# Will this change to a Trainium2 kernel pass its check?

The kernel runs 3 model parts in a row (gte, moonl, ernie) on the 8 cores of one Trainium2 chip. It is written with Tile and Bass and kept as a source tree under src/, which a build step joins into one file. The check builds it, runs it in the instruction-level simulator with the race detector on, and compares the outputs with a reference. The source before the change passes.

## The change

~~~diff
--- a/src/moonl/first.py
+++ b/src/moonl/first.py
@@ -63,38 +63,40 @@
     pe.wait_ge(s.fh, 1)
     pe.wait_ge(s.xf1, 3 * GOT)
     half(k, m.mwg, 4)
+def pe_up(k):
+    half(k, k.m.mwu, 5)
 def pe(k):
     pe, m, s = k.nc.tensor, k.m, k.s
-    half(k, m.mwu, 5)
-    side.pe_squares(k)
     pe.wait_ge(s.fa, 2)
     out = k.bank.f32(6, 8 * COLS).rearrange("p (m c) -> p m c", m=8)
     for f in range(len(HIDDEN)):
         for i in range(8):
             last = pe.matmul(out[:, i], m.mwd[:, f, i * 128 : i * 128 + 128], m.fhid[:, f, :], start=f == 0 and i == 0, stop=f == len(HIDDEN) - 1 and i == 7)
-        k.fill(1)
     last.then_inc(s.fd, 1)
-    k.fill(26)
+    side.pe_mean(k)
+    side.pe_squares(k)
+    k.fill(32)
     side.pe_rows(k)
 def act(k):
     act, m, s = k.nc.scalar, k.m, k.s
     act.preload_act_table(CFG.FUNC)
-    side.act_squares(k)
     act.wait_ge(s.fg, 1)
     act.activation(m.fact[:], k.bank.f32(4, len(HIDDEN) * COLS), CFG.FUNC).then_inc(s.fa, 1)
     act.preload_act_table_set(TABLES)
-    side.act_rstd(k)
-def dve(k):
+def dve_hidden(k):
     dve, m, s = k.nc.vector, k.m, k.s
     dve.wait_ge(s.fg, 2)
     dve.wait_ge(s.fa, 1)
     dve.tensor_tensor(m.fhid[:].rearrange("p f c -> p (f c)"), m.fact[:], k.bank.f32(5, len(HIDDEN) * COLS), op=ALU.mult).then_inc(s.fa, 1)
+def dve(k):
+    dve, m, s = k.nc.vector, k.m, k.s
     dve.wait_ge(s.fd, 1)
     dve.tensor_copy(m.fpart[:].rearrange("p b (m n) -> p b m n", m=8), down(k)).then_inc(s.fp, 1)
     for j, x in enumerate((0, 1)):
         b = SLOT.index(x)
         dve.tensor_tensor(columns(m.fu[:, j]), columns(residual(k)[:, b]), down(k)[:, b], op=ALU.add).then_inc(s.fs, 1)
     flat = lambda ap: ap.rearrange("p j n -> p (j n)")
+    side.dve_center(k)
     side.dve_out(k)
     for x in range(1, 4):
         dve.wait_ge(s.fs, x + 1)
--- a/src/moonl/oproj.py
+++ b/src/moonl/oproj.py
@@ -1,4 +1,4 @@
-from src.common import exchange, warm
+from src.common import exchange
 from src.common.consts import col
 from src.common.exchange import GOT
 from src.common.isa import ALU, cast
@@ -23,21 +23,21 @@
     for r in range(8):
         last = pe.transpose(k.bank.bf(6, 512)[:, 64 * r : 64 * r + 64], m.mixR[:, r, :], k.c.id[:64, :64])
     last.then_inc(s.mtd, 1)
-    warm.keep(k, 2, 1)
+    first.pe_gate(k)
     pe.wait_ge(s.mtd, 4)
     for j in range(8):
         for r in range(8):
             last = pe.matmul(out(k)[:, j, :], m.mwo[:, r, j * 128 : j * 128 + 128], m.mixT[:, r, :], start=r == 0, stop=r == 7)
     last.then_inc(s.op, 1)
-    first.pe_gate(k)
+    first.pe_up(k)
     rms_pe(k, 2, 2, m.sq2[:], k.bank.f32(1, 64), range(8))
-    side.pe_mean(k)
 def act(k):
     m, s = k.m, k.s
     first.act_norm(k)
     keys.act(k, keys.LATE)
     k.nc.scalar.wait_ge(s.mtd, 3)
     k.nc.scalar.copy(m.mixT[:].rearrange("p r n -> p (r n)"), k.bank.bf(6, 512)).then_inc(s.mtd, 1)
+    first.act(k)
     k.nc.scalar.wait_ge(s.rx, 2)
     rms_act(k, 2, 2, m.x2[:], m.sq2[:], m.rs2[:], k.bank.f32(1, 64), 8, k.c.eps[:, 1:2])
 def dve(k):
@@ -52,8 +52,8 @@
         dve.tensor_tensor(m.x2[:, a : b + 1], out(k)[:, a : b + 1], x(k, a, b), op=ALU.add).then_inc(s.rx, 1)
     dve.wait_ge(s.rx, 2)
     dve.tensor_tensor(m.xg2[:], m.x2[:], cast(col(k, "moonl_g_m"), 64), op=ALU.mult).then_inc(s.ng, 1)
+    first.dve_hidden(k)
     rms_dve(k, 2, 2, m.xg2[:], m.rs2[:], m.h2[:, 0])
-    side.dve_center(k)
 def pool(k):
     first.pool_send(k)
     k.nc.gpsimd.wait_ge(k.s.no, H2)
--- a/src/schedule.py
+++ b/src/schedule.py
@@ -39,9 +39,9 @@
     items += [gate(s.s_x1, 3 * SENT)] + out_w + gate_up[:3]
     items += [gate(s.s_part, 3 * SENT), gate(s.gt, 4)] + gate_up[3:] + keys[:3]
     items += [gate(s.s_lat, 4 * SENT), gate(s.up, 4)] + keys[3:] + [gate(s.mz, 1)] + down_w + e_loads.key_value_w(k)
-    items += [gate(s.vp, 4)] + values[:3] + [gate(s.s_mmix, SENT)] + e_keys.gates(gate, s, 8) + queries[:2]
-    items += [gate(s.s_h2, 3 * SENT)] + e_keys.gates(gate, s, len(e_keys.GROUPS)) + queries[2:]
-    last = [gate(s.s_f2, 4 * SENT)] + values[3:] + e_loads.out_w(k)
+    items += [gate(s.vp, 4)] + values[:3] + [gate(s.s_mmix, SENT), gate(s.fh, 1)] + e_keys.gates(gate, s, 8) + queries[:2]
+    items += e_keys.gates(gate, s, len(e_keys.GROUPS)) + queries[2:]
+    last = [gate(s.s_h2, 3 * SENT), gate(s.s_f2, 4 * SENT)] + values[3:] + e_loads.out_w(k)
     return items, last + e_loads.gate_w(k) + e_loads.up_w(k) + e_loads.down_w(k)
 def sp(k):
     nc, s = k.nc, k.s
@@ -140,7 +140,8 @@
     m_ahead.act_exp(k)
     attention.act(k, k.ma)
     m_oproj.act(k)
-    m_first.act(k)
+    g_side.act_squares(k)
+    g_side.act_rstd(k)
     e_qkv.act(k)
     m_mlp.act_up(k, (0,))
     e_attn.act(k)
~~~

## Review

The change reorders the PE, activation and vector work in first.py and oproj.py of moonl, and moves DMA gates in schedule.py. The first question is what the unchanged first.py holds: which semaphores, banks and tiles do its functions use?

~~~text
$ cat -n src/moonl/first.py | sed -n '1,80p'
1	from src.common import exchange
2	from src.common.consts import col
3	from src.common.exchange import GOT
4	from src.common.isa import ALU, BF, F32, cast, spread
5	from src.common.norms import TABLES, rms_act, rms_pe
6	from src.common.stream import landed
7	from src.ernie import keys
8	from src.gte import side
9	from src.moonl.config import CFG, FIRST, HIDDEN
10	from src.moonl.inp import x
11	SLOT = (1, 0, 2, 3)
12	OWN = SLOT.index(0)
13	N = 8 * FIRST
14	COLS = len(SLOT) * FIRST
15	def normed(k):
16	    return k.m.hF[:, :, 0 : N // 2].bitcast(BF).rearrange("p b (t n) -> p b t n", t=8)
17	def residual(k):
18	    return k.m.hF[:, :, N // 2 : N // 2 + N]
19	def down(k):
20	    return k.bank.f32(6, 8 * COLS).rearrange("p (m b n) -> p b m n", m=8, b=len(SLOT))
21	def columns(ap):
22	    return ap.rearrange("p (t n) -> p t n", t=8)
23	def own(k):
24	    return columns(residual(k)[:, OWN])
25	def dve_residual(k, out):
26	    dve = k.nc.vector
27	    dve.wait_ge(k.s.fw, 5)
28	    for a, b in ((0, 6), (6, 8)):
29	        dve.tensor_tensor(own(k)[:, a:b], out[:, a:b, 0:FIRST], x(k, a, b - 1)[:, :, 0:FIRST], op=ALU.add).then_inc(k.s.fx, 1)
30	def act_norm(k):
31	    act, m, s = k.nc.scalar, k.m, k.s
32	    act.wait_ge(s.fx, 2)
33	    rms_act(k, 2, 1, own(k), columns(m.fsq[:]), m.frs[:], k.bank.f32(3, FIRST, at=480), 8, k.c.eps[:, 1:2])
34	def pe_squares(k):
35	    rms_pe(k, 2, 1, columns(k.m.fsq[:]), k.bank.f32(3, FIRST, at=480), range(8))
36	def dve_norm(k):
37	    dve, m, s = k.nc.vector, k.m, k.s
38	    dve.wait_ge(s.fx, 2)
39	    dve.tensor_tensor(columns(m.fxg[:]), own(k), cast(col(k, "moonl_g_m"), FIRST), op=ALU.mult).then_inc(s.ng, 1)
40	    dve.wait_ge(s.ng, 4)
41	    dve.wait_ge(s.nr, 4)
42	    dve.tensor_tensor(normed(k)[:, OWN], columns(m.fxg[:]), spread(m.frs[:], 1, 8), op=ALU.mult).then_inc(s.fh, 1)
43	def pool_send(k):
44	    m, s = k.m, k.s
45	    k.nc.gpsimd.wait_ge(s.fh, 1)
46	    exchange.to_die(k, [(x, m.hF[:, SLOT.index(x)], m.hF[:, OWN], s.xf1) for x in range(1, 4)], s.sent)
47	def pool_clear(k):
48	    k.nc.gpsimd.wait_ge(k.s.op, 1)
49	    k.nc.gpsimd.memset(k.m.mwd[:, 5], 0.0).then_inc(k.s.mz, 1)
50	    k.nc.gpsimd.memset(k.m.land1[:].bitcast(F32), 0.0).then_inc(k.s.mz, 1)
51	def half(k, w, b):
52	    out = k.bank.f32(b, len(HIDDEN) * COLS).rearrange("p (f b n) -> p f b n", f=len(HIDDEN), b=len(SLOT))
53	    for f, first in enumerate(HIDDEN):
54	        for t in range(8):
55	            last = k.nc.tensor.matmul(out[:, f], w[:, t, first : first + 128], normed(k)[:, :, t, :], start=t == 0, stop=t == 7)
56	    last.then_inc(k.s.fg, 1)
57	def pe_gate(k):
58	    pe, m, s = k.nc.tensor, k.m, k.s
59	    for name in ("mwg", "mwu", "mwd"):
60	        landed(k, pe, name)
61	    pe.wait_ge(s.kev_a, len(keys.ON_ACT))
62	    pe.wait_ge(s.kev_d, len(keys.ON_DVE))
63	    pe.wait_ge(s.fh, 1)
64	    pe.wait_ge(s.xf1, 3 * GOT)
65	    half(k, m.mwg, 4)
66	def pe(k):
67	    pe, m, s = k.nc.tensor, k.m, k.s
68	    half(k, m.mwu, 5)
69	    side.pe_squares(k)
70	    pe.wait_ge(s.fa, 2)
71	    out = k.bank.f32(6, 8 * COLS).rearrange("p (m c) -> p m c", m=8)
72	    for f in range(len(HIDDEN)):
73	        for i in range(8):
74	            last = pe.matmul(out[:, i], m.mwd[:, f, i * 128 : i * 128 + 128], m.fhid[:, f, :], start=f == 0 and i == 0, stop=f == len(HIDDEN) - 1 and i == 7)
75	        k.fill(1)
76	    last.then_inc(s.fd, 1)
77	    k.fill(26)
78	    side.pe_rows(k)
79	def act(k):
80	    act, m, s = k.nc.scalar, k.m, k.s
~~~

first.py lines 17-76 show the semaphores fx, nr, ng, fh, fg, fa, fd and the banks 3 to 6. Lines 47-50 make pool_clear wait for op before it raises mz, and pe_gate at lines 59-64 waits for mwd to land. A first hazard is a circle of op, mz and mwd, because pe_gate now stands ahead of the op increment. What do lines 79 onward add for act and dve?

~~~text
$ cat -n src/moonl/first.py | sed -n '79,140p'
79	def act(k):
80	    act, m, s = k.nc.scalar, k.m, k.s
81	    act.preload_act_table(CFG.FUNC)
82	    side.act_squares(k)
83	    act.wait_ge(s.fg, 1)
84	    act.activation(m.fact[:], k.bank.f32(4, len(HIDDEN) * COLS), CFG.FUNC).then_inc(s.fa, 1)
85	    act.preload_act_table_set(TABLES)
86	    side.act_rstd(k)
87	def dve(k):
88	    dve, m, s = k.nc.vector, k.m, k.s
89	    dve.wait_ge(s.fg, 2)
90	    dve.wait_ge(s.fa, 1)
91	    dve.tensor_tensor(m.fhid[:].rearrange("p f c -> p (f c)"), m.fact[:], k.bank.f32(5, len(HIDDEN) * COLS), op=ALU.mult).then_inc(s.fa, 1)
92	    dve.wait_ge(s.fd, 1)
93	    dve.tensor_copy(m.fpart[:].rearrange("p b (m n) -> p b m n", m=8), down(k)).then_inc(s.fp, 1)
94	    for j, x in enumerate((0, 1)):
95	        b = SLOT.index(x)
96	        dve.tensor_tensor(columns(m.fu[:, j]), columns(residual(k)[:, b]), down(k)[:, b], op=ALU.add).then_inc(s.fs, 1)
97	    flat = lambda ap: ap.rearrange("p j n -> p (j n)")
98	    side.dve_out(k)
99	    for x in range(1, 4):
100	        dve.wait_ge(s.fs, x + 1)
101	        dve.wait_ge((s.xp3_1, s.xp3_2, s.xp3_3)[x - 1], 2 * GOT if x == 3 else GOT)
102	        out = k.e.x6[:].rearrange("p j t n -> p (j t n)") if x == 3 else flat(m.fu[:])
103	        dve.tensor_tensor(out, flat(m.fu[:]), flat(m.frecv[:, x - 1]), op=ALU.add).then_inc(s.y3 if x == 3 else s.fs, 1)
104	def pool(k):
105	    m, s = k.m, k.s
106	    k.nc.gpsimd.wait_ge(s.fp, 1)
107	    two, three = SLOT.index(2), SLOT.index(3)
108	    exchange.to_die(k, [(1, m.frecv[:, 0], m.fpart[:, 0:2], s.xp3_1), (2, m.frecv[:, 1], m.fpart[:, two : three + 1], s.xp3_2),
109	                        (3, m.frecv[:, 2, 0], m.fpart[:, three], s.xp3_3), (3, m.frecv[:, 2, 1], m.fpart[:, two], s.xp3_3)], s.s_f2)
110	    side.pool_rows(k)
~~~

The first.py lines do not yet show who loads mwd or in what queue position. The question for oproj.py is where pe_gate and the op increment stand before the change, and what pe_gate was placed behind there.

~~~text
$ cat -n src/moonl/oproj.py | sed -n '1,70p'
1	from src.common import exchange, warm
2	from src.common.consts import col
3	from src.common.exchange import GOT
4	from src.common.isa import ALU, cast
5	from src.common.norms import H2, rms_act, rms_dve, rms_pe
6	from src.common.stream import landed
7	from src.ernie import keys
8	from src.gte import side
9	from src.moonl import ahead, first
10	from src.moonl.inp import x
11	def out(k):
12	    return k.bank.f32(0, 512).rearrange("p (t n) -> p t n", t=8)
13	def pe(k):
14	    pe, m, s = k.nc.tensor, k.m, k.s
15	    landed(k, pe, "mwo")
16	    pe.wait_ge(s.dg, 16)
17	    pe.wait_ge(s.nm, 5)
18	    ahead.pe_out(k)
19	    keys.pe(k, keys.LATE[0:2])
20	    first.pe_squares(k)
21	    keys.pe(k, keys.LATE[2:])
22	    pe.wait_ge(s.xm, GOT)
23	    for r in range(8):
24	        last = pe.transpose(k.bank.bf(6, 512)[:, 64 * r : 64 * r + 64], m.mixR[:, r, :], k.c.id[:64, :64])
25	    last.then_inc(s.mtd, 1)
26	    warm.keep(k, 2, 1)
27	    pe.wait_ge(s.mtd, 4)
28	    for j in range(8):
29	        for r in range(8):
30	            last = pe.matmul(out(k)[:, j, :], m.mwo[:, r, j * 128 : j * 128 + 128], m.mixT[:, r, :], start=r == 0, stop=r == 7)
31	    last.then_inc(s.op, 1)
32	    first.pe_gate(k)
33	    rms_pe(k, 2, 2, m.sq2[:], k.bank.f32(1, 64), range(8))
34	    side.pe_mean(k)
35	def act(k):
36	    m, s = k.m, k.s
37	    first.act_norm(k)
38	    keys.act(k, keys.LATE)
39	    k.nc.scalar.wait_ge(s.mtd, 3)
40	    k.nc.scalar.copy(m.mixT[:].rearrange("p r n -> p (r n)"), k.bank.bf(6, 512)).then_inc(s.mtd, 1)
41	    k.nc.scalar.wait_ge(s.rx, 2)
42	    rms_act(k, 2, 2, m.x2[:], m.sq2[:], m.rs2[:], k.bank.f32(1, 64), 8, k.c.eps[:, 1:2])
43	def dve(k):
44	    dve, m, s = k.nc.vector, k.m, k.s
45	    first.dve_residual(k, ahead.out(k))
46	    keys.dve(k, keys.LATE[0:2])
47	    first.dve_norm(k)
48	    keys.dve(k, keys.LATE[2:])
49	    side.dve_total(k)
50	    dve.wait_ge(s.op, 2)
51	    for a, b in ((0, 5), (6, 7)):
52	        dve.tensor_tensor(m.x2[:, a : b + 1], out(k)[:, a : b + 1], x(k, a, b), op=ALU.add).then_inc(s.rx, 1)
53	    dve.wait_ge(s.rx, 2)
54	    dve.tensor_tensor(m.xg2[:], m.x2[:], cast(col(k, "moonl_g_m"), 64), op=ALU.mult).then_inc(s.ng, 1)
55	    rms_dve(k, 2, 2, m.xg2[:], m.rs2[:], m.h2[:, 0])
56	    side.dve_center(k)
57	def pool(k):
58	    first.pool_send(k)
59	    k.nc.gpsimd.wait_ge(k.s.no, H2)
60	    exchange.to_die(k, [(x, k.m.h2[:, x], k.m.h2[:, 0], k.s.xx2) for x in range(1, 4)], k.s.s_h2)
61	    side.pool_gain(k)
~~~

Whether mwd is loaded behind the gate on mz is still open from first.py. The question for schedule.py is which list holds down_w, what stands ahead of it in its queue, and in which order pool calls the moonl functions.

~~~text
$ cat -n src/schedule.py | sed -n '1,80p'
1	from types import SimpleNamespace
2	from src.common import arena, attention, consts, params, sems, stream
3	from src.common import exchange, fill, warm
4	from src.common.exchange import FIRST_GOT, SENT
5	from src.ernie import attn as e_attn
6	from src.ernie import keys as e_keys
7	from src.ernie import loads as e_loads
8	from src.ernie import mlp as e_mlp
9	from src.ernie import oproj as e_oproj
10	from src.ernie import plan as e_plan
11	from src.ernie import qkv as e_qkv
12	from src.gte import attn as g_attn
13	from src.gte import loads as g_loads
14	from src.gte import mlp as g_mlp
15	from src.gte import oproj as g_oproj
16	from src.gte import plan as g_plan
17	from src.gte import qkv as g_qkv
18	from src.gte import rows as g_rows
19	from src.gte import side as g_side
20	from src.gte import turn as g_turn
21	from src.moonl import ahead as m_ahead
22	from src.moonl import attn as m_attn
23	from src.moonl import first as m_first
24	from src.moonl import inp as m_inp
25	from src.moonl import lift as m_lift
26	from src.moonl import loads as m_loads
27	from src.moonl import mlp as m_mlp
28	from src.moonl import oproj as m_oproj
29	from src.moonl import plan as m_plan
30	from src.moonl import proj as m_proj
31	from src.moonl import reorder as m_reorder
32	from src.moonl import rows as m_rows
33	def loads(k):
34	    s, gate = k.s, stream.gate
35	    out_w, gate_up, down_w, keys, queries, values = m_loads.out_w(k), m_loads.gate_up_w(k), m_loads.down_w(k), e_loads.keys(k), e_loads.queries(k), e_loads.values(k)
36	    m_queries = m_loads.queries(k)
37	    items = g_loads.own(k) + m_queries[:6]
38	    items += [gate(s.s_mix, 2 * SENT)] + m_queries[6:] + m_loads.latent(k)
39	    items += [gate(s.s_x1, 3 * SENT)] + out_w + gate_up[:3]
40	    items += [gate(s.s_part, 3 * SENT), gate(s.gt, 4)] + gate_up[3:] + keys[:3]
41	    items += [gate(s.s_lat, 4 * SENT), gate(s.up, 4)] + keys[3:] + [gate(s.mz, 1)] + down_w + e_loads.key_value_w(k)
42	    items += [gate(s.vp, 4)] + values[:3] + [gate(s.s_mmix, SENT)] + e_keys.gates(gate, s, 8) + queries[:2]
43	    items += [gate(s.s_h2, 3 * SENT)] + e_keys.gates(gate, s, len(e_keys.GROUPS)) + queries[2:]
44	    last = [gate(s.s_f2, 4 * SENT)] + values[3:] + e_loads.out_w(k)
45	    return items, last + e_loads.gate_w(k) + e_loads.up_w(k) + e_loads.down_w(k)
46	def sp(k):
47	    nc, s = k.nc, k.s
48	    first = g_loads.inputs(k) + g_loads.out_w(k) + g_loads.gate_w(k) + g_loads.up_w(k) + g_loads.down_w(k)
49	    sizes = []
50	    stream.issue(k, first, sizes, bound=None)
51	    k.pid = nc.sync.partition_id()
52	    rest, last = loads(k)
53	    k.at = stream.places(first + rest + last)
54	    stream.issue(k, rest, sizes)
55	    stream.issue(k, last, sizes, stream.CALM)
56	    nc.sync.wait_ge(s.rw, 3)
57	    nc.sync.wait_ge(s.l0, 2 * FIRST_GOT)
58	    nc.sync.nop().then_inc(s.done0, 1)
59	def pool(k):
60	    nc, s = k.nc, k.s
61	    consts.pool(k)
62	    g_qkv.pool_fill(k)
63	    g_turn.pool(k)
64	    g_qkv.pool(k, k.g.wkh, k.g.wk, "wk")
65	    g_qkv.pool(k, k.g.wqh, k.g.wq, "wq")
66	    exchange.hello(k)
67	    consts.pool_loads(k)
68	    attention.pool(k, k.ga)
69	    g_attn.pool(k)
70	    g_oproj.pool(k)
71	    m_reorder.pool(k)
72	    m_first.pool_clear(k)
73	    g_mlp.pool(k)
74	    m_inp.pool(k)
75	    m_proj.pool(k)
76	    m_lift.pool(k)
77	    g_rows.pool(k)
78	    g_side.pool_parts(k)
79	    attention.pool(k, k.ma)
80	    e_mlp.clear(k)
~~~

schedule.py places pool_clear at line 72, ahead of g_mlp.pool, and oproj.py line 50 waits for op at 2, so mz needs the first op increment, likely the gte one. Hazard list: the mwd circle; fg, fa, ng, nr and op counts; bank 6; side order. The norm helpers rms_act, rms_pe and rms_dve drive shared counters that the printed lines only name. Which semaphores and thresholds do the helpers in src/common/norms.py use?

~~~text
$ grep -rnE . src/common/norms.py
1:from src.common import warm
2:from src.common.isa import ACT, ALU, cast, spread
3:TABLES = "natural_log_exp_and_others"
4:X1M, X1S, X1, X1F, Y0, H, H2, Y0S, EH6, EH2 = range(1, 11)
5:def colsum(nc, out, ones, src, tiles, start=True, stop=True):
6:    for j, t in enumerate(tiles):
7:        last = nc.tensor.matmul(out, ones, src[:, t, :], start=start and j == 0, stop=stop and j == len(tiles) - 1)
8:    return last
9:def act_rstd(k, total, count, eps, n, rs):
10:    act, s = k.nc.scalar, k.s
11:    act.activation(rs, total, ACT.Ln, bias=eps, scale=1.0 / count).then_inc(s.nl, 1)
12:    act.wait_ge(s.nl, n + 1)
13:    act.activation(rs, rs, ACT.Exp, scale=-0.5).then_inc(s.nr, 1)
14:def ln_pe_mean(k, srcs, out):
15:    for j, (sem, count, view) in enumerate(srcs):
16:        k.nc.tensor.wait_ge(sem, count)
17:        last = colsum(k.nc, out, k.c.ones[:], view, range(view.shape[1]), j == 0, j == len(srcs) - 1)
18:    last.then_inc(k.s.ns, 1)
19:def ln_pe_squares(k, ln, rms, sq, out):
20:    k.nc.tensor.wait_ge(k.s.nq, ln + rms + 1)
21:    colsum(k.nc, out, k.c.ones[:], sq, range(sq.shape[1])).then_inc(k.s.ns, 1)
22:def ln_act_squares(k, ln, c, sq):
23:    k.nc.scalar.wait_ge(k.s.nc, ln + 1)
24:    k.nc.scalar.activation(sq, c, ACT.Square).then_inc(k.s.nq, 1)
25:def ln_act_rstd(k, ln, rms, count, rs, out, eps):
26:    k.nc.scalar.wait_ge(k.s.ns, 2 * ln + rms + 2)
27:    act_rstd(k, out, count, eps, ln + rms, rs)
28:def ln_pool(k, ln, rms, c, xg, gain):
29:    pool, s = k.nc.gpsimd, k.s
30:    pool.wait_ge(s.nc, ln + 1)
31:    pool.tensor_tensor(xg, c, cast(gain, c.shape[2]), op=ALU.mult).then_inc(s.ng, 1)
32:def ln_dve_sum(k, a, b, zb, z):
33:    k.nc.vector.tensor_tensor(zb, a, b, op=ALU.add).then_inc(k.s.zb, 1)
34:    k.nc.vector.tensor_tensor(z, a, b, op=ALU.add).then_inc(k.s.nz, 1)
35:def ln_dve_center(k, ln, rms, z, c, total):
36:    dve, s = k.nc.vector, k.s
37:    n = z.shape[1]
38:    dve.wait_ge(s.ns, 2 * ln + rms + 1)
39:    dve.wait_ge(s.nz, ln + 1)
40:    dve.scalar_tensor_tensor(c, spread(total, 1, n), -1.0 / (128 * n), z, op0=ALU.mult, op1=ALU.add).then_inc(s.nc, 1)
(62 lines in all)
~~~

The output gives the count names in norms.py lines 9-40. The side module is named in first.py and oproj.py, but none of its lines have been printed. What do pe_mean, pe_squares, dve_center, dve_out and pool_gain in side.py wait on and write?

~~~text
$ cat -n src/gte/side.py | sed -n '40,95p'
40	def act_parts(k):
41	    act, g, s = k.nc.scalar, k.g, k.s
42	    act.wait_ge(s.dn, RUN)
43	    act.copy(g.partS[:].rearrange("p x (m n) -> p x m n", m=6), down(k)[:, 1:4])
44	    act.copy(g.ownS[:], down(k)[:, 0]).then_inc(s.pt, 1)
45	def pool_parts(k):
46	    g, s = k.g, k.s
47	    k.nc.gpsimd.wait_ge(s.pt, PART)
48	    exchange.to_die(k, [(x, g.psumS[:, x - 1], g.partS[:, x - 1], s.xps) for x in range(1, 4)], s.sent)
49	def received(k):
50	    return k.g.psumS[:].rearrange("p x (t n) -> p x t n", t=6)
51	def pool_sum(k):
52	    pool, g, s = k.nc.gpsimd, k.g, k.s
53	    pool.wait_ge(s.no, norms.X1F)
54	    pool.wait_ge(s.xps, 3 * GOT)
55	    for j, more in enumerate((g.ownS[:], received(k)[:, 0], received(k)[:, 1])):
56	        if j:
57	            pool.wait_ge(s.su, SUMS + j)
58	        pool.tensor_tensor(g.x1F[:], g.x1F[:], more, op=ALU.add).then_inc(s.su, 1)
59	def dve_total(k):
60	    k.nc.vector.wait_ge(k.s.su, SUMS + 3)
61	    norms.ln_dve_sum(k, k.g.x1F[:], received(k)[:, 2], k.g.zbS[:], k.g.zS[:])
62	def sums(k):
63	    return k.bank.f32(6, SIDE, at=256), k.bank.f32(1, SIDE, at=256)
64	def pe_mean(k):
65	    norms.ln_pe_mean(k, [(k.s.zb, 3, k.g.zbS[:])], sums(k)[0])
66	def dve_center(k):
67	    norms.ln_dve_center(k, 2, 3, k.g.zS[:], k.g.cS[:], sums(k)[0])
68	def act_squares(k):
69	    norms.ln_act_squares(k, 2, k.g.cS[:], k.g.sqS[:])
70	def pool_gain(k):
71	    norms.ln_pool(k, 2, 3, k.g.cS[:], k.g.xgS[:], col(k, "gte_g_m"))
72	def pe_squares(k):
73	    norms.ln_pe_squares(k, 2, 3, k.g.sqS[:], sums(k)[1])
74	def act_rstd(k):
75	    norms.ln_act_rstd(k, 2, 3, 768, k.g.rsS[:], sums(k)[1], k.c.eps[:, 0:1])
76	def dve_out(k):
77	    norms.ln_dve_out(k, 2, 3, k.g.cS[:], k.g.xgS[:], k.g.rsS[:], col(k, "gte_b_m"), ((k.g.y0S[:], slice(0, SIDE)),))
78	def turned(k):
79	    return k.bank.bf(6, 768, rows=(0, SIDE))
80	def pe_rows(k):
81	    pe, s = k.nc.tensor, k.s
82	    pe.wait_ge(s.fs, 2)
83	    pe.wait_ge(s.no, norms.Y0S)
84	    for t in range(6):
85	        last = pe.transpose(turned(k)[:, t * 128 : t * 128 + 128], k.g.y0S[:, t, :], k.c.id[:])
86	    last.then_inc(s.rwp, 1)
87	def dve_rows(k):
88	    dve, g, s = k.nc.vector, k.g, k.s
89	    dve.wait_ge(s.rwp, 2)
90	    dve.tensor_copy(g.rows[64:80], turned(k)).then_inc(s.rw, 1)
91	    dve.wait_ge(s.rw, 2)
92	    dve.tensor_copy(g.land0[:, 0, :], g.rows[:]).then_inc(s.rw, 1)
93	def pool_rows(k):
94	    k.nc.gpsimd.wait_ge(k.s.rw, 2)
95	    exchange.to_first(k, [k.g.land0[64:80, r, :] for r in range(8)], k.g.rows[64:80], k.s.l0)
~~~

The grep ended at line 40 of norms.py. What counts do ln_act_rstd's siblings and rms_act, rms_pe and rms_dve wait for at ln 2 and rms 2, in lines 40 to 62?

~~~text
$ cat -n src/common/norms.py | sed -n '41,62p'
41	def ln_dve_out(k, ln, rms, c, xg, rs, bias, outs):
42	    dve, s = k.nc.vector, k.s
43	    dve.wait_ge(s.ng, ln + rms + 1)
44	    dve.wait_ge(s.nr, ln + rms + 1)
45	    dve.tensor_tensor(c, xg, spread(rs, 1, c.shape[1]), op=ALU.mult).then_inc(s.nt, 1)
46	    dve.wait_ge(s.nt, ln + 1)
47	    for out, cols in outs:
48	        dve.tensor_tensor(out, c[:, :, cols], cast(bias, out.shape[2]), op=ALU.add).then_inc(s.no, 1)
49	def rms_act(k, ln, rms, x, sq, rs, psum, tiles, eps):
50	    act, s = k.nc.scalar, k.s
51	    act.activation(sq, x, ACT.Square).then_inc(s.nq, 1)
52	    act.wait_ge(s.ns, 2 * ln + rms + 1)
53	    act_rstd(k, psum, 128 * tiles, eps, ln + rms, rs)
54	def rms_pe(k, ln, rms, sq, psum, tiles):
55	    nc, s = k.nc, k.s
56	    nc.tensor.wait_ge(s.nq, ln + rms + 1)
57	    colsum(nc, psum, k.c.ones[:], sq, tiles).then_inc(s.ns, 1)
58	def rms_dve(k, ln, rms, xg, rs, out):
59	    dve, s = k.nc.vector, k.s
60	    dve.wait_ge(s.ng, ln + rms + 1)
61	    dve.wait_ge(s.nr, ln + rms + 1)
62	    dve.tensor_tensor(out, xg, spread(rs, 1, xg.shape[1]), op=ALU.mult).then_inc(s.no, 1)
~~~

Side.py line 63 puts the mean at f32 offset 256 of bank 6, and first.py line 71 puts down, 8 times COLS columns wide, in bank 6. The changed PE writes the mean, with start set, after fd, with no wait for the dve reads of down. What do the docs say about the start flag and the bank?

~~~text
$ grep -rnE 'start=|start flag|zero region|2 ?KB|pending|accumulat' docs
(library or docs, not printed)
~~~

docs/trainium-docs/engines/06-advanced-details.md line 154 says start clears the has_written bits of a bank region and leaves its data, pointing to 02-psum.md. What does the psum page say of a PE write beside another engine's read in one bank?

~~~text
$ grep -rnE 'same bank|one bank|collision|conflict|concurren|fatal|zero region|while' docs/trainium-docs/memories/02-psum.md
(library or docs, not printed)
~~~

02-psum.md line 206 says the race detector reports unordered accesses of two engines to one bank and quadrant, whatever their bytes. The remaining guard of pe_mean against the dve reads of down is the wait on zb in side.py line 65. Which lines of src/ increment or wait on zb, and which wait on fs, fp and fd?

~~~text
$ grep -rnE 's\.(zb|fs|fp|fd|fa|fg|su)\b|ln_dve_sum|ln_pe_mean' src
src/gte/side.py:57:            pool.wait_ge(s.su, SUMS + j)
src/gte/side.py:58:        pool.tensor_tensor(g.x1F[:], g.x1F[:], more, op=ALU.add).then_inc(s.su, 1)
src/gte/side.py:60:    k.nc.vector.wait_ge(k.s.su, SUMS + 3)
src/gte/side.py:61:    norms.ln_dve_sum(k, k.g.x1F[:], received(k)[:, 2], k.g.zbS[:], k.g.zS[:])
src/gte/side.py:65:    norms.ln_pe_mean(k, [(k.s.zb, 3, k.g.zbS[:])], sums(k)[0])
src/gte/side.py:82:    pe.wait_ge(s.fs, 2)
src/gte/mlp.py:27:    norms.ln_pe_mean(k, [(s.zb, 2, tiles(g.vb[:])), (s.xp1_3, GOT, tiles(g.psum[:, 2]))], mean[:, 0:MAIN])
src/gte/mlp.py:40:    act.wait_ge(s.su, 3)
src/gte/mlp.py:41:    act.copy(g.vb[:], g.u[:]).then_inc(s.zb, 1)
src/gte/mlp.py:50:    dve.wait_ge(s.su, 2)
src/gte/mlp.py:52:    dve.wait_ge(s.su, 3)
src/gte/oproj.py:32:    norms.ln_pe_mean(k, [(s.zb, 1, g.zb[:])], mean)
src/gte/oproj.py:54:    norms.ln_dve_sum(k, out(k), g.xoT[:], g.zb[:], g.z[:])
src/moonl/first.py:56:    last.then_inc(k.s.fg, 1)
src/moonl/first.py:70:    pe.wait_ge(s.fa, 2)
src/moonl/first.py:76:    last.then_inc(s.fd, 1)
src/moonl/first.py:83:    act.wait_ge(s.fg, 1)
src/moonl/first.py:84:    act.activation(m.fact[:], k.bank.f32(4, len(HIDDEN) * COLS), CFG.FUNC).then_inc(s.fa, 1)
src/moonl/first.py:89:    dve.wait_ge(s.fg, 2)
src/moonl/first.py:90:    dve.wait_ge(s.fa, 1)
src/moonl/first.py:91:    dve.tensor_tensor(m.fhid[:].rearrange("p f c -> p (f c)"), m.fact[:], k.bank.f32(5, len(HIDDEN) * COLS), op=ALU.mult).then_inc(s.fa, 1)
src/moonl/first.py:92:    dve.wait_ge(s.fd, 1)
src/moonl/first.py:93:    dve.tensor_copy(m.fpart[:].rearrange("p b (m n) -> p b m n", m=8), down(k)).then_inc(s.fp, 1)
src/moonl/first.py:96:        dve.tensor_tensor(columns(m.fu[:, j]), columns(residual(k)[:, b]), down(k)[:, b], op=ALU.add).then_inc(s.fs, 1)
src/moonl/first.py:100:        dve.wait_ge(s.fs, x + 1)
src/moonl/first.py:103:        dve.tensor_tensor(out, flat(m.fu[:]), flat(m.frecv[:, x - 1]), op=ALU.add).then_inc(s.y3 if x == 3 else s.fs, 1)
src/moonl/first.py:106:    k.nc.gpsimd.wait_ge(s.fp, 1)
src/moonl/mlp.py:33:    dve.wait_ge(s.su, U0 + 3)
src/common/mlp.py:58:    k.nc.vector.tensor_tensor(u, x, out(k, cfg, 0), op=ALU.add).then_inc(k.s.su, 1)
src/common/mlp.py:65:            dve.wait_ge(s.su, u0 + j)
src/common/mlp.py:66:        dve.tensor_tensor(u, u if j else x, recv[:, slot - 1], op=ALU.add).then_inc(s.su, 1)
src/common/norms.py:14:def ln_pe_mean(k, srcs, out):
src/common/norms.py:32:def ln_dve_sum(k, a, b, zb, z):
src/common/norms.py:33:    k.nc.vector.tensor_tensor(zb, a, b, op=ALU.add).then_inc(k.s.zb, 1)
~~~

The bank numbers passed to k.bank.f32 and k.bank.bf have been read as PSUM banks without the class. How does Banks in src/common/arena.py map the bank number and the offset at?

~~~text
$ grep -rnE . src/common/arena.py
1:from types import SimpleNamespace
2:from src.common.isa import BF, F32, P
3:KB = 1024
4:CONST, CONST_END = 16 * KB, 21 * KB
5:LAND, LAND_END = 21 * KB, 58 * KB
6:ACTS, ACTS_END = 58 * KB, 97 * KB
7:BEYOND, LAST = ACTS + 31 * KB, ACTS_END - 1152
8:W0, W1, W2, W3, END = 97 * KB, 125 * KB, 137 * KB, 171 * KB, 223 * KB + 512
9:BANK = 512
10:def place(nc, plan):
11:    return SimpleNamespace(**{n: nc.alloc_sbuf_tensor_at(n, list(shape), dtype, offset=off) for n, (off, shape, dtype) in plan.items()})
12:def stack(start, end, *items):
13:    plan, at = {}, start
14:    for name, shape, dtype in items:
15:        size = 4 if dtype == F32 else 2
16:        for n in shape[1:]:
17:            size *= n
18:        plan[name] = (at, shape, dtype)
19:        at += (size + 31) // 32 * 32
20:    assert at <= end, (items[0][0], at, end)
21:    return plan
22:class Banks:
23:    def __init__(self, nc):
24:        self.all = nc.alloc_psum_tensor("banks", [P, 8 * BANK], F32)
25:    def f32(self, bank, cols, rows=(0, P), at=0):
26:        return self.all[rows[0]:rows[1], bank * BANK + at : bank * BANK + at + cols]
27:    def bf(self, bank, cols, rows=(0, P), at=0):
28:        return self.all[rows[0]:rows[1], bank * BANK + at // 2 : bank * BANK + (at + cols) // 2].bitcast(BF)
~~~

The circle of mwd is avoided only if mz hangs on the first op. Which lines of src/ increment or wait on op, mz and fh, moonl files included?

~~~text
$ grep -rnE 's\.(op|mz|fh|s_h2|s_mmix|xm|xf1|fw)\b' src
src/gte/oproj.py:29:    last.then_inc(s.op, 1)
src/gte/oproj.py:53:    dve.wait_ge(s.op, 1)
src/ernie/mlp.py:49:    k.nc.gpsimd.wait_ge(k.s.mz, 2)
src/moonl/first.py:27:    dve.wait_ge(k.s.fw, 5)
src/moonl/first.py:42:    dve.tensor_tensor(normed(k)[:, OWN], columns(m.fxg[:]), spread(m.frs[:], 1, 8), op=ALU.mult).then_inc(s.fh, 1)
src/moonl/first.py:45:    k.nc.gpsimd.wait_ge(s.fh, 1)
src/moonl/first.py:46:    exchange.to_die(k, [(x, m.hF[:, SLOT.index(x)], m.hF[:, OWN], s.xf1) for x in range(1, 4)], s.sent)
src/moonl/first.py:48:    k.nc.gpsimd.wait_ge(k.s.op, 1)
src/moonl/first.py:49:    k.nc.gpsimd.memset(k.m.mwd[:, 5], 0.0).then_inc(k.s.mz, 1)
src/moonl/first.py:50:    k.nc.gpsimd.memset(k.m.land1[:].bitcast(F32), 0.0).then_inc(k.s.mz, 1)
src/moonl/first.py:63:    pe.wait_ge(s.fh, 1)
src/moonl/first.py:64:    pe.wait_ge(s.xf1, 3 * GOT)
src/moonl/attn.py:51:    exchange.to_all(k, m.mixR[:], m.mix[:], k.s.xm, k.s.s_mmix, "rearrange", "R (S i) b n -> S (b i) R n", i=16)
src/moonl/ahead.py:19:    last.then_inc(k.s.fw, 1)
src/moonl/ahead.py:22:    dve.wait_ge(s.fw, 1)
src/moonl/ahead.py:36:    last.then_inc(s.fw, 1)
src/moonl/ahead.py:40:    last.then_inc(s.fw, 1)
src/moonl/ahead.py:43:    dve.wait_ge(s.fw, 2)
src/moonl/ahead.py:45:    dve.wait_ge(s.fw, 3)
src/moonl/ahead.py:58:    last.then_inc(s.fw, 1)
src/moonl/ahead.py:61:    dve.wait_ge(s.fw, 4)
src/moonl/ahead.py:69:    last.then_inc(s.fw, 1)
src/moonl/oproj.py:22:    pe.wait_ge(s.xm, GOT)
src/moonl/oproj.py:31:    last.then_inc(s.op, 1)
src/moonl/oproj.py:50:    dve.wait_ge(s.op, 2)
src/moonl/oproj.py:60:    exchange.to_die(k, [(x, k.m.h2[:, x], k.m.h2[:, 0], k.s.xx2) for x in range(1, 4)], k.s.s_h2)
src/schedule.py:41:    items += [gate(s.s_lat, 4 * SENT), gate(s.up, 4)] + keys[3:] + [gate(s.mz, 1)] + down_w + e_loads.key_value_w(k)
src/schedule.py:42:    items += [gate(s.vp, 4)] + values[:3] + [gate(s.s_mmix, SENT)] + e_keys.gates(gate, s, 8) + queries[:2]
src/schedule.py:43:    items += [gate(s.s_h2, 3 * SENT)] + e_keys.gates(gate, s, len(e_keys.GROUPS)) + queries[2:]
~~~

The grep shows zb raised at norms.py line 33 and gte/mlp.py line 41, no wait on fp or fs on PE before pe_mean, and arena.py line 26 maps both views into bank 6. mz needs op at 1. The mean races with the dve reads of down by 02-psum.md line 206. Does the check report that conflict?

## Verdict

1. The change moves pe_mean from behind rms_pe to behind the down matmuls, and dve_center behind the reads of down. It also advances pe_gate, moves the queue gate on s_h2 back and adds one on fh.
2. The mwd circle does not arise: pool_clear (first.py 48) needs op at 1, raised by gte/oproj.py 29; the moonl op is the second.
3. The new order of engines holds no circle: act waits for fg 1 ahead of rx, PE raises op before pe_up, dve_hidden follows x2, and rms_pe gets nq from act. The ns, nr, nq and ng steps keep their order.
4. Bank 6 weighs most. down and the mean (side.py 63, f32 offset 256) share it on all partitions. Before, dve_center read the mean before dve raised fa to 2, and PE waited for that; pe_mean preceded down. Now PE raises fd and at once writes the mean; its wait, zb 3 (side.py 65), was met by dve_total, before op 2. dve reads down after fd (first.py 93, 96). PE waits for fs only in pe_rows (side.py 82).
5. 02-psum.md 206: unordered accesses of two engines to one bank and quadrant are reported even with disjoint bytes. This fires as a data race.

Forecast: data race.

## The check

~~~text
tile_stack_gte_moonl_ernie.py: 47 modules, 2211 lines
E   concourse.bass_interp.WorkerRaceCondition: Worker process crashed during simulation: 1 (exit code 1), 2 (exit code 1), 3 (exit code 1), 4 (exit code 1), 5 (exit code 1), 6 (exit code 1), 7 (exit code 1), 8 (exit code 1)
E   Worker 1 raised bass_rust.PsumBankConflict: PSUM bank conflict (core 0): DVE READ(banks) and the earlier PE WRITE(banks) both use PSUM bank 6, partitions 0-31, and nothing orders them: the earlier instruction is PE instruction #1252 and engine DVE is only synchronized with PE instructions through #1246. Two engines may not access one 2048-byte PSUM bank within the same 32-partition quadrant at the same time, reads included and whether or not their bytes overlap (here partitions 0-127 on PE and 0-127 on DVE): the bank is one single-ported RAM per partition and the hardware does not arbitrate. On trn2 the NEFF runs to completion and NRT reports TRAINIUM_NC_ERROR_TYPE_PSUM_COLLISION (NRT_EXEC_COMPLETED_WITH_ERR, code 1004), a colliding read can return corrupted data and a colliding Activation or DVE write is mostly dropped; measured for every pairing of a PE write, an Activation read or write and a DVE read or write in one block, clean across quadrants and across banks. Order the two with a semaphore wait, or put them on different banks. (neuron-cc's scheduler fences such pairs, in 
E   Prior Instruction I-9314 :  PE Matmult out=[dt.float32@banks_set+3328:[[4096, 128], [1, 16]]] in=[dt.bfloat16@timed_kernel/zbS_166_set+80:[[96, 128], [1, 16]], dt.bfloat16@timed_kernel/ones_97_set:[[128, 128], [1, 128]]] start_tensor_calc=False stop_tensor_calc=True tile_size=(128, 128) tile_position=(0, 0)  update:S[ns]++1 layer=timed_kernel
E   Current Instruction I-10613 : DVE TensorCopy wait:S[fd]>=1 out=[dt.bfloat16@timed_kernel/fpart_238_set:[[96, 128], [1, 96]]] in=[dt.float32@banks_set+3072:[[4096, 128], [3, 4], [12, 8], [1, 3]]]  update:S[fp]++1 layer=timed_kernel
E   Prior WRITE AP: PhysicalAccessPattern(ap=[[4096, 128], [1, 16]], offset=3328, dtype=dt.float32, dynamic_ap_info=None, memref='banks', memsetref='banks_set', shape_register=None, bass_ap=None)
E   Current READ AP: PhysicalAccessPattern(ap=[[4096, 128], [3, 4], [12, 8], [1, 3]], offset=3072, dtype=dt.float32, dynamic_ap_info=None, memref='banks', memsetref='banks_set', shape_register=None, bass_ap=None)
E   Prior Instruction Traceback:
E     File "test_sim_stack_gte_moonl_ernie.py", line 1161, in test_tile_stack_gte_moonl_ernie
E       _rtest()
E     File "test_sim_stack_gte_moonl_ernie.py", line 867, in test_tile_stack_gte_moonl_ernie
E       _ret = tile_stack_gte_moonl_ernie_kernel(tc, ins, outs)
E     File "src/main.py:6, in tile_stack_gte_moonl_ernie_kernel
E       schedule__run(tc, ins, outs)
E     File "src/schedule.py:202, in schedule__run
E       program(k)
E     File "src/schedule.py:118, in schedule__pe
E       moonl_first__pe(k)
E     File "src/moonl/first.py:76, in moonl_first__pe
E       gte_side__pe_mean(k)
E     File "src/gte/side.py:65, in gte_side__pe_mean
E       common_norms__ln_pe_mean(k, [(k.s.zb, 3, k.g.zbS[:])], gte_side__sums(k)[0])
E     File "src/common/norms.py:17, in common_norms__ln_pe_mean
E       last = common_norms__colsum(k.nc, out, k.c.ones[:], view, range(view.shape[1]), j == 0, j == len(srcs) - 1)
E     File "src/common/norms.py:7, in common_norms__colsum
E       last = nc.tensor.matmul(out, ones, src[:, t, :], start=start and j == 0, stop=stop and j == len(tiles) - 1)
E   Current Instruction Traceback:
E     File "test_sim_stack_gte_moonl_ernie.py", line 1161, in test_tile_stack_gte_moonl_ernie
E       _rtest()
E     File "test_sim_stack_gte_moonl_ernie.py", line 867, in test_tile_stack_gte_moonl_ernie
E       _ret = tile_stack_gte_moonl_ernie_kernel(tc, ins, outs)
E     File "src/main.py:6, in tile_stack_gte_moonl_ernie_kernel
E       schedule__run(tc, ins, outs)
E     File "src/schedule.py:202, in schedule__run
E       program(k)
E     File "src/schedule.py:172, in schedule__dve
E       moonl_first__dve(k)
E     File "src/moonl/first.py:94, in moonl_first__dve
E       dve.tensor_copy(m.fpart[:].rearrange("p b (m n) -> p b m n", m=8), moonl_first__down(k)).then_inc(s.fp, 1)
E   (The other workers' errors are in this exception's `raised`, and on stderr.)
1 failed
~~~

## Finding the cause

The run confirmed the conflict in bank 6: fpart's copy at f32 element offset 3072 of the banks tensor against the mean of pe_mean at element offset 3328. This patch makes PE wait for the first two fs increments before the mean. Does the check then find any further unordered pair?

The message names the PE matmul of pe_mean, which raises ns, and the DVE copy into fpart, both in PSUM bank 6. The change put side.pe_mean straight behind the down matmuls in first.py. PE raises fd and then writes the mean; its one wait, zb 3 (side.py line 65), was met by dve_total. Meanwhile dve, released by fd, reads down from the same bank for fpart and the two slices of fu. Nothing orders those reads with the mean, and disjoint offsets do not help in one bank and quadrant. Before the change, pe_mean preceded the down matmuls and dve_center preceded fhid, whose fa increment PE awaited. The second fs increment follows the three dve reads of down, so a wait for it closes the gap.

~~~diff
--- a/src/moonl/first.py
+++ b/src/moonl/first.py
@@ -73,6 +73,7 @@
         for i in range(8):
             last = pe.matmul(out[:, i], m.mwd[:, f, i * 128 : i * 128 + 128], m.fhid[:, f, :], start=f == 0 and i == 0, stop=f == len(HIDDEN) - 1 and i == 7)
     last.then_inc(s.fd, 1)
+    pe.wait_ge(s.fs, 2)
     side.pe_mean(k)
     side.pe_squares(k)
     k.fill(32)
~~~

The check should pass. PE waits until dve has finished its three reads of bank 6, and dve does not need the mean before dve_center, which follows both fs increments, so no circle arises. The down matmuls and the exchange of fpart keep their earlier place.

~~~text
tile_stack_gte_moonl_ernie.py: 47 modules, 2212 lines
Relative error of output 0 in the simulator: 3.686e-03
Relative error of output 1 in the simulator: 6.474e-03
Relative error of output 2 in the simulator: 8.240e-03
1 passed
~~~

## Why

The change put side.pe_mean in src/moonl/first.py behind the down matmuls. PE raises fd, then writes the mean into PSUM bank 6, where dve, released by fd, reads down for fpart and fu. The wait of pe_mean on zb 3 covers its input zbS, not those reads. The first run reported PsumBankConflict between the mean's matmul and the fpart copy, although their columns differ. With only a PE wait for fs at 2 added ahead of pe_mean, the check passed.

In bank 6, shared by down and the side mean, the order that failed let PE write the mean with no wait for dve's reads of down; the orders that held made PE wait, before writing the second of the two, for dve's reads of the first: through fa before the change, through fs in the version that passed.

Read before the verdict: src/moonl/first.py:1-80, src/moonl/first.py:79-140, src/moonl/oproj.py:1-70, src/schedule.py:1-80, src/gte/side.py:40-95, src/common/norms.py:41-62.
